# Will this change to a Trainium2 kernel pass its check?

The kernel runs 3 model parts in a row (dcn, ernie, nllbd) on the 8 cores of one Trainium2 chip. It is written with Tile and Bass and kept as a source tree under src/, which a build step joins into one file. The check builds it, runs it in the instruction-level simulator with the race detector on, and compares the outputs with a reference. The source before the change passes.

## The change

~~~diff
--- a/src/common/kernel.py
+++ b/src/common/kernel.py
@@ -1,7 +1,7 @@
 class Kernel:
     def __init__(self, tc, ins, outs):
         self.tc, self.nc, self.ins, self.outs = tc, tc.nc, ins, outs
-        self.arena = self.stream = self.exchange = self.consts = None
+        self.arena = self.stream = self.exchange = self.pipes = None
         self.live = {}
     def new(self, name):
         tile = self.live[name] = self.arena.sb(name)
--- a/src/common/matmul.py
+++ b/src/common/matmul.py
@@ -4,7 +4,7 @@
     return w.rearrange("p k (m c) -> p k m c", c=128)
 def strided(w, n):
     return w.rearrange("p k (c m) -> p k m c", m=n)
-def project(k, accs, ms, parts, column=0, first=True, last=True):
+def project(k, accs, ms, parts, column=0, first=True, last=True, filled=None):
     nc = k.nc
     steps = [(w, w0 + kt, x, kt) for w, w0, x, n in parts for kt in range(n)]
     groups, at = [], 0
@@ -14,13 +14,16 @@
     for g, group in enumerate(groups):
         for m in ms:
             for i, (w, row, x, kt) in enumerate(group):
-                nc.tensor.matmul(
+                stop = last and g == len(groups) - 1 and i == len(group) - 1 and accs.closes_bank(m)
+                mm = nc.tensor.matmul(
                     accs(m),
                     lhsT=w[:, row, column + m],
                     rhs=x[:, kt],
                     start=first and g + i == 0 and accs.opens_bank(m),
-                    stop=last and g == len(groups) - 1 and i == len(group) - 1 and accs.closes_bank(m),
+                    stop=stop,
                 )
+                if stop and filled:
+                    filled(mm)
 class Accumulators:
     def __init__(self, k, banks, width, blocks, name="acc", used=None):
         per = 512 // width
@@ -30,6 +33,8 @@
         self.per, self.tiles = per, [k.arena.bank(b, (128, per, width), F32, name=name) for b in banks[:need]]
     def opens_bank(self, m):
         return m % self.per == 0
+    def bank(self, m):
+        return m // self.per
     def closes_bank(self, m):
         return m % self.per == self.per - 1 or m == self.blocks - 1
     def __call__(self, m):
--- /dev/null
+++ b/src/common/pipeline.py
@@ -0,0 +1,30 @@
+from contextlib import contextmanager
+from src.common.matmul import project
+NAMES = ("filled", "half", "other", "written")
+class Pipes:
+    def __init__(self, tc):
+        self.sets = [{n: tc.alloc_semaphore(f"{n}{i}") for n in NAMES} for i in range(2)]
+        self.turn = 0
+    def next(self):
+        self.turn += 1
+        return self.sets[self.turn % 2]
+class Unit:
+    def __init__(self, k, sems):
+        self.k, self.sems, self.counts = k, sems, dict.fromkeys(NAMES, 0)
+    def product(self, acc, ms, parts, column=0):
+        project(self.k, acc, ms, parts, column=column, filled=lambda mm: self.signal(mm, "filled"))
+    def signal(self, instruction, name):
+        self.counts[name] += 1
+        instruction.then_inc(self.sems[name], 1)
+    def wait(self, engine, name, count):
+        engine.wait_ge(self.sems[name], count)
+@contextmanager
+def unit(k, tiles):
+    done = {}
+    u = Unit(k, k.pipes.next())
+    with k.tc.tile_critical(done=done):
+        yield u
+        for name, count in u.counts.items():
+            if count:
+                done[(u.sems[name], count)] = list(tiles) if name == "written" else []
+
--- a/src/dcn/cross.py
+++ b/src/dcn/cross.py
@@ -1,5 +1,6 @@
 from concourse import mybir
-from src.common.matmul import Accumulators, project, strided
+from src.common.matmul import Accumulators, strided
+from src.common.pipeline import unit
 from src.dcn import config as c
 ALU = mybir.AluOpType
 def layer(k, i, banks):
@@ -7,12 +8,18 @@
     first, xo, xp = k["dcn.x0o"], k[f"dcn.x{i}o"], k[f"dcn.x{i}p"]
     w = [strided(t[:], c.KT) for t in k.stream.both(f"dcn.c{i}")]
     acc = Accumulators(k, banks, c.ROWS, c.KT)
-    project(k, acc, range(c.KT), [(w[0], 0, xo, c.KT), (w[1], 0, xp, c.KT)])
-    out = k.new(f"dcn.x{i + 1}o")
-    for m in range(c.KT):
-        tmp = k.tmp[:, m % 2, :]
-        nc.vector.scalar_tensor_tensor(tmp, acc(m), v.col(f"c{i}", m), first[:, m, :], op0=ALU.add, op1=ALU.mult)
-        nc.vector.tensor_tensor(out[:, m, :], tmp, xo[:, m, :], op=ALU.add)
+    out, tmp = k.new(f"dcn.x{i + 1}o"), k.new("dcn.tmp")
+    with unit(k, [out, tmp, *acc.tiles]) as u:
+        u.product(acc, range(c.KT), [(w[0], 0, xo, c.KT), (w[1], 0, xp, c.KT)])
+        for m in range(c.KT):
+            u.wait(nc.vector, "filled", acc.bank(m) + 1)
+            gated = nc.vector.scalar_tensor_tensor(
+                tmp[:, m, :], acc(m), v.col(f"c{i}", m), first[:, m, :], op0=ALU.add, op1=ALU.mult
+            )
+            u.signal(gated, "half")
+        for m in range(c.KT):
+            u.wait(nc.vector, "half", m + 1)
+            u.signal(nc.vector.tensor_tensor(out[:, m, :], tmp[:, m, :], xo[:, m, :], op=ALU.add), "written")
     k.stream.release(f"dcn.c{i}.0", f"dcn.c{i}.1")
     if i < 2:
         k.exchange.swap([(k[f"dcn.x{i + 1}p"][:], out[:])])
--- a/src/dcn/deep.py
+++ b/src/dcn/deep.py
@@ -1,31 +1,31 @@
 from concourse import mybir
 from src.common.matmul import Accumulators, project, strided
+from src.common.pipeline import unit
 from src.dcn import config as c
 ACT = mybir.ActivationFunctionType
-def _relu(k, acc, out, at, n, bias):
-    for m in range(n):
-        k.nc.scalar.activation(out[:, at + m, :], acc(m), ACT.Relu, bias=k.dcn_vec.col(bias, at + m))
+def _layer(k, acc, parts, column, out, bias):
+    with unit(k, [out, *acc.tiles]) as u:
+        u.product(acc, range(acc.blocks), parts, column)
+        for m in range(acc.blocks):
+            u.wait(k.nc.scalar, "filled", acc.bank(m) + 1)
+            at = column + m
+            relu = k.nc.scalar.activation(out[:, at, :], acc(m), ACT.Relu, bias=k.dcn_vec.col(bias, at))
+            u.signal(relu, "written")
 def first(k, i, banks):
     out = k["dcn.h1o"] if i else k.new("dcn.h1o")
     w = [strided(t[:], 2 * c.KT) for t in k.stream.both("dcn.d1")]
     acc = Accumulators(k, banks, c.ROWS, c.KT)
-    project(k, acc, range(c.KT), [(w[0], 0, k["dcn.x0o"], c.KT), (w[1], 0, k["dcn.x0p"], c.KT)], column=i * c.KT)
-    _relu(k, acc, out, i * c.KT, c.KT, "d1")
+    _layer(k, acc, [(w[0], 0, k["dcn.x0o"], c.KT), (w[1], 0, k["dcn.x0p"], c.KT)], i * c.KT, out, "d1")
     if i:
         k.stream.release("dcn.d1.0", "dcn.d1.1")
     at = slice(i * c.KT, (i + 1) * c.KT)
     k.exchange.swap([(k["dcn.h1p"][:, at], out[:, at])])
-def second(k, i, bank, between=None):
+def second(k, i, bank):
     out = k["dcn.h2o"] if i else k.new("dcn.h2o")
     n = c.KT // 2
     w, peer = [strided(t[:], c.KT) for t in k.stream.both("dcn.d2")], k["dcn.h1p"]
     acc = Accumulators(k, [bank], c.ROWS, n)
-    for m in range(n):
-        parts = [(w[0], 0, k["dcn.h1o"], 8), (w[1], 0, peer, 4), (w[1], 4, peer[:, 4:], 4)]
-        project(k, acc, [m], parts, column=i * n)
-        if between and m == 0:
-            between()
-    _relu(k, acc, out, i * n, n, "d2")
+    _layer(k, acc, [(w[0], 0, k["dcn.h1o"], 8), (w[1], 0, peer, 4), (w[1], 4, peer[:, 4:], 4)], i * n, out, "d2")
     if i:
         k.stream.release("dcn.d2.0", "dcn.d2.1")
     at = slice(i * n, (i + 1) * n)
--- a/src/dcn/plan.py
+++ b/src/dcn/plan.py
@@ -20,7 +20,7 @@
     ("dcn.h1p", (128, 2 * c.KT, c.ROWS), BF16, "dcn.load", "dcn.d2"),
     ("dcn.h2o", BLOCK, BF16, "dcn.d2", "ernie.qkv"),
     ("dcn.h2p", BLOCK, BF16, "dcn.load", "dcn.d3"),
-    ("dcn.tmp", (128, 2, c.ROWS), BF16, "dcn.load", "dcn.d2"),
+    ("dcn.tmp", BLOCK, BF16, "dcn.load", "dcn.d2"),
     ("dcn.cen", BLOCK, BF16, "dcn.d2", "dcn.d3"),
     ("dcn.sq", BLOCK, BF16, "dcn.d2", "dcn.d2"),
     ("dcn.stat.o", (128, 2, c.ROWS), F32, "dcn.d2", "ernie.qkv"),
--- a/src/ernie/mlp.py
+++ b/src/ernie/mlp.py
@@ -1,6 +1,7 @@
 from concourse import mybir
 from src.common import norms
-from src.common.matmul import Accumulators, project, strided
+from src.common.matmul import Accumulators, strided
+from src.common.pipeline import unit
 from src.ernie import config as c
 ALU = mybir.AluOpType
 ACT = mybir.ActivationFunctionType
@@ -10,30 +11,38 @@
     weights = [strided(k.stream.get("ernie." + w)[:], c.MT) for w in ("gate", "up")]
     for turn, first in enumerate(range(0, c.MT, n)):
         accs = [Accumulators(k, [b], 512 // n, n, used=width) for b in pairs[turn % len(pairs)]]
-        for acc, w in zip(accs, weights):
-            project(k, acc, range(n), [(w, 0, gx, 2 * c.KT)], column=first)
-            yield
-        gate, value = (a.tiles[0][:, :, :width] for a in accs)
-        _join(k, gate, value, norms.over(k[name + ".r"][:], n), act[:, turn % 2], hid[:, first : first + n, :])
+        with unit(k, [hid, act, *(a.tiles[0] for a in accs)]) as u:
+            for acc, w in zip(accs, weights):
+                u.product(acc, range(n), [(w, 0, gx, 2 * c.KT)], column=first)
+            gate, value = (a.tiles[0][:, :, :width] for a in accs)
+            _join(k, u, gate, value, norms.over(k[name + ".r"][:], n), act[:, turn % 2], hid[:, first : first + n, :])
         yield
-def _join(k, gate, value, r, work, out):
-    g, s, u = (work[:, i] for i in range(3))
-    k.nc.vector.tensor_tensor(g, gate, r, op=ALU.mult)
-    k.nc.scalar.activation(s, g, ACT.Silu)
-    k.nc.vector.tensor_tensor(u, value, r, op=ALU.mult)
-    k.nc.vector.tensor_tensor(out, s, u, op=ALU.mult)
+def _join(k, u, gate, value, r, work, out):
+    vector, scalar = k.nc.vector, k.nc.scalar
+    g, s, v = (work[:, i] for i in range(3))
+    u.wait(vector, "filled", 1)
+    u.signal(vector.tensor_tensor(g, gate, r, op=ALU.mult), "half")
+    u.wait(scalar, "half", 1)
+    u.signal(scalar.activation(s, g, ACT.Silu), "other")
+    u.wait(vector, "filled", 2)
+    u.signal(vector.tensor_tensor(v, value, r, op=ALU.mult), "half")
+    u.wait(vector, "other", 1)
+    u.wait(vector, "half", 2)
+    u.signal(vector.tensor_tensor(out, s, v, op=ALU.mult), "written")
 def down(k, part, banks, sent=None):
     nc, name, n = k.nc, part.name, part.n
     w = k.stream.get("ernie.down")[:].rearrange("p k (b c m) -> p b k m c", b=2, m=c.KT)
     hid, send, out, x, pp = k[name + ".hid"], k.new(name + ".part"), k.new(name + ".yo"), k[name + ".x1"], k[name + ".pp"]
     for half, use in enumerate(banks):
         acc = Accumulators(k, use, 512 // (c.KT // len(use)), c.KT, used=2 * n)
-        for m in range(c.KT):
-            project(k, acc, [m], [(w[:, half], 0, hid, c.MT)])
-            yield
-        for m in range(c.KT):
-            copy = nc.vector.tensor_copy if m % 2 else nc.scalar.copy
-            copy(send[:, half, :, m, :], acc(m).rearrange("p (a n) -> p a n", a=2))
+        with unit(k, [send, *acc.tiles]) as u:
+            u.product(acc, range(c.KT), [(w[:, half], 0, hid, c.MT)])
+            for b, filled in enumerate(acc.tiles):
+                engine, copy = (nc.vector, nc.vector.tensor_copy) if (b + half) % 2 else (nc.scalar, nc.scalar.copy)
+                blocks = slice(b * acc.per, (b + 1) * acc.per)
+                u.wait(engine, "filled", b + 1)
+                u.signal(copy(send[:, half, :, blocks], filled[:, :, : 2 * n].rearrange("p m (a n) -> p a m n", a=2)), "written")
+        yield
     k.exchange.die(pp[:], lambda rank, q: send[:, (rank ^ q) % 2, q // 2], (0, 1, 2, 3))
     if sent:
         sent()
--- a/src/schedule.py
+++ b/src/schedule.py
@@ -4,6 +4,7 @@
 from src.common.arena import Arena
 from src.common.exchange import Exchange
 from src.common.kernel import Kernel
+from src.common.pipeline import Pipes
 from src.common.spmd import Core
 from src.common.stream import CALM, SLOT, Stream
 from src.dcn import config as dcn_config
@@ -51,6 +52,7 @@
         me, other = Core(nc.sync), Core(nc.scalar)
         load.vectors(k, nc.scalar)
         load.fetch(k, load.tiles(k), me, nc.sync)
+        k.pipes = Pipes(tc)
         k.stream = Stream(tc, k.arena.sbuf_pool, k.arena.where["ring"], RING, nc.sync)
         dcn = dcn_plan.loads(ins, me)
         k.stream.follow(dcn[:6])
@@ -76,8 +78,8 @@
         steps(rest)
         store(k, 1, k.done2, k.y1, slice(192, 768))
         k.exchange.finish()
-FILL = {"mo": 3, "x1": 2, "pp": 3, "over": 4, "norm a": 2, "m0": 2, "y0": 3}
-FILL |= {"norm c": 4, "softmax 1": 3, "m1": 5, "y1": 5, "norm m": 4, "hid": 4, "y2": 1}
+FILL = {"mo": 3, "x1": 2, "pp": 3, "over": 4, "norm a": 2, "m0": 2, "y0": 2}
+FILL |= {"norm c": 1, "softmax 1": 1, "m1": 2, "y1": 1, "norm m": 1, "hid": 1, "y2": 1}
 def steps(work, n=None):
     for _ in work if n is None else range(n):
         if n is not None:
@@ -86,7 +88,6 @@
     warm.spin(k, 7, 36)
     load.turn(k)
     ernie_tables.fetch(k, other, k.nc.scalar)
-    k.tmp = k.new("dcn.tmp")
     k.dcn_vec.cast()
     k.dcn_vec.add("d3", "n", dcn_config.KT)
     cross.layer(k, 0, [0, 1])
@@ -99,7 +100,8 @@
     k.stream.follow(nllbd[:1] + ernie + nllbd[1:])
     deep.second(k, 0, 2)
     cross.layer(k, 2, [0, 1])
-    deep.second(k, 1, 3, lambda: norm.center(k, 6))
+    norm.center(k, 6)
+    deep.second(k, 1, 3)
     norm.variance(k, 7)
     last = deep.Third(k, [0, 1, 4, 5])
     last.own()
~~~

## Review

Nothing has been looked at so far beyond the change itself. The change wraps matmuls and their consumers in tile_critical blocks with hand-counted semaphores from two alternating sets. The question here is how src/schedule.py orders these units around streams, exchanges and the stepped work.

~~~text
$ cat -n src/schedule.py | sed -n '1,80p'
1	from contextlib import ExitStack
2	from concourse import mybir
3	from src.common import consts, norms, warm
4	from src.common.arena import Arena
5	from src.common.exchange import Exchange
6	from src.common.kernel import Kernel
7	from src.common.spmd import Core
8	from src.common.stream import CALM, SLOT, Stream
9	from src.dcn import config as dcn_config
10	from src.dcn import cross, deep, load, norm
11	from src.dcn import out as dcn_out
12	from src.dcn import plan as dcn_plan
13	from src.ernie import attention, mlp, oproj, qkv
14	from src.ernie import config as ernie_config
15	from src.ernie import out as ernie_out
16	from src.ernie import plan as ernie_plan
17	from src.ernie import tables as ernie_tables
18	from src.nllbd import config as nllbd_config
19	from src.nllbd import inputs, layer, memory
20	from src.nllbd import plan as nllbd_plan
21	from src.nllbd import tables as nllbd_tables
22	BF16 = mybir.dt.bfloat16
23	ET = mybir.EngineType
24	STAGES = [
25	    *("dcn.load", "dcn.c0", "dcn.d1", "dcn.c1", "dcn.d2", "dcn.d3", "ernie.qkv"),
26	    *("early.attn", "early.mlp", "nllbd.mem", "nllbd.run", "late.attn", "late.mlp"),
27	]
28	BESIDE = {
29	    "late.attn": {"early.attn", "early.mlp", "nllbd.mem", "nllbd.run"},
30	    "late.mlp": {"early.mlp", "nllbd.mem", "nllbd.run"},
31	}
32	RING = 27
33	def buffers():
34	    ring = [("ring", (128, RING * SLOT // 2), BF16, STAGES[0], STAGES[-1])]
35	    fixed = [(n, s, d, STAGES[0], STAGES[-1]) for n, s, d in consts.BUFFERS]
36	    return ring + fixed + dcn_plan.BUFFERS + ernie_plan.BUFFERS + nllbd_plan.BUFFERS
37	def shards():
38	    return dcn_config.shards() | ernie_config.shards() | nllbd_config.shards()
39	def run(tc, ins, outs):
40	    nc = tc.nc
41	    k = Kernel(tc, ins, outs)
42	    with ExitStack() as stack:
43	        k.arena = Arena(tc, STAGES, buffers(), BESIDE)
44	        k.arena.open(stack)
45	        k.y0 = nc.dram_tensor("y0_rank0", [1024, 1024], BF16)
46	        k.y1 = nc.dram_tensor("y1_rank0", [768, 1024], BF16)
47	        landing = dcn_plan.SHARED + ernie_plan.SHARED + nllbd_plan.SHARED
48	        for name in landing:
49	            k.new(name)
50	        shared = [k[n][:] for n in landing] + [k.y0[:, :], k.y1[:, :]]
51	        me, other = Core(nc.sync), Core(nc.scalar)
52	        load.vectors(k, nc.scalar)
53	        load.fetch(k, load.tiles(k), me, nc.sync)
54	        k.stream = Stream(tc, k.arena.sbuf_pool, k.arena.where["ring"], RING, nc.sync)
55	        dcn = dcn_plan.loads(ins, me)
56	        k.stream.follow(dcn[:6])
57	        k.stream.depth = CALM
58	        k.stream.follow(dcn[6:])
59	        consts.build(k)
60	        k.exchange = stack.enter_context(Exchange(tc, sems=48, shared=shared))
61	        norms.load_tables(k)
62	        stages(k, me, other)
63	def stages(k, me, other):
64	    with k.tc.manual_schedule(engines={ET.PE, ET.Activation, ET.DVE, ET.Pool, ET.SP}):
65	        first_layer(k, me, other)
66	        early, late = ernie_config.EARLY, ernie_config.LATE
67	        qkv.own(k)
68	        qkv.peer(k)
69	        steps(k.memory)
70	        k.stream.release("nllbd.memory")
71	        attention.values(k, 0)
72	        rest = other_work(k, late)
73	        fill = lambda gap: steps(rest, FILL.get(gap, 0))
74	        front(k, early, fill)
75	        layer.run(k, [4, 5, 6, 7], fill, lambda: stored_early(k))
76	        steps(rest)
77	        store(k, 1, k.done2, k.y1, slice(192, 768))
78	        k.exchange.finish()
79	FILL = {"mo": 3, "x1": 2, "pp": 3, "over": 4, "norm a": 2, "m0": 2, "y0": 3}
80	FILL |= {"norm c": 4, "softmax 1": 3, "m1": 5, "y1": 5, "norm m": 4, "hid": 4, "y2": 1}
~~~

The change edits the second half of src/schedule.py as well, including FILL and the order of norm.center. The question is what the start and the rest of the schedule do with k.tmp and with the steps generator.

~~~text
$ cat -n src/schedule.py | sed -n '79,158p'
79	FILL = {"mo": 3, "x1": 2, "pp": 3, "over": 4, "norm a": 2, "m0": 2, "y0": 3}
80	FILL |= {"norm c": 4, "softmax 1": 3, "m1": 5, "y1": 5, "norm m": 4, "hid": 4, "y2": 1}
81	def steps(work, n=None):
82	    for _ in work if n is None else range(n):
83	        if n is not None:
84	            next(work, None)
85	def first_layer(k, me, other):
86	    warm.spin(k, 7, 36)
87	    load.turn(k)
88	    ernie_tables.fetch(k, other, k.nc.scalar)
89	    k.tmp = k.new("dcn.tmp")
90	    k.dcn_vec.cast()
91	    k.dcn_vec.add("d3", "n", dcn_config.KT)
92	    cross.layer(k, 0, [0, 1])
93	    deep.first(k, 0, [2, 3])
94	    deep.first(k, 1, [4, 5])
95	    nllbd_tables.fetch(k, k.nc.scalar)
96	    cross.layer(k, 1, [0, 1])
97	    ernie, nllbd = ernie_plan.loads(k.ins, me), nllbd_plan.loads(k.ins, me)
98	    memory.fetch(k, k.nc.sync)
99	    k.stream.follow(nllbd[:1] + ernie + nllbd[1:])
100	    deep.second(k, 0, 2)
101	    cross.layer(k, 2, [0, 1])
102	    deep.second(k, 1, 3, lambda: norm.center(k, 6))
103	    norm.variance(k, 7)
104	    last = deep.Third(k, [0, 1, 4, 5])
105	    last.own()
106	    k.nllbd_vec.cast()
107	    nllbd_tables.mask(k)
108	    k.memory = memory.run(k, [2, 3])
109	    steps(k.memory, 8)
110	    ernie_tables.build(k, 6)
111	    norm.finish(k)
112	    last.peer()
113	    warm.spin(k, 7, 40)
114	    norm.output(k, last.acc)
115	def other_work(k, part):
116	    yield from attention.Attention(k, part, [0, 1], [2], [3]).steps()
117	    yield from oproj.run(k, part, [0, 1])
118	    norms.load_tables(k)
119	    oproj.peer(k, part, 2)
120	    yield
121	    yield from mlp.up(k, part, [(2, 3), (0, 1)])
122	    yield from mlp.down(k, part, [[0, 1, 2, 3]] * 2)
123	    ernie_out.turn(k, part, [0, 1])
124	    k.done2 = ernie_out.send(k, part)
125	    k.stream.release(*("ernie." + n for n in ("o", "gate", "up", "down")))
126	    yield
127	def store(k, i, done, gathered, rows):
128	    body = lambda: k.nc.sync.dma_start(out=k.outs[i][rows, :], in_=gathered[rows, :])
129	    k.exchange.on_rank0([(*done, gathered[:, :])], [ET.SP], body)
130	def stored_early(k):
131	    store(k, 0, k.done0, k.y0, slice(0, 1024))
132	    store(k, 1, k.done1, k.y1, slice(0, 192))
133	def front(k, part, fill):
134	    steps(attention.Attention(k, part, [4, 5], [6], [7]).steps())
135	    fill("mo")
136	    steps(oproj.run(k, part, [4]))
137	    fill("x1")
138	    oproj.peer(k, part, 5)
139	    steps(mlp.up(k, part, [(6, 7), (4, 5)]))
140	    steps(mlp.down(k, part, [[6], [7]], lambda: fill("pp")))
141	    ernie_out.turn(k, part, [4])
142	    inputs.hand_over(k, k[part.name + ".out0"])
143	    k.done1 = ernie_out.send(k, part)
144	    steps(dcn_out.send(k, [6, 7]))
~~~

The schedule runs other_work in steps between front and layer parts, all under manual_schedule. The contract of tile_critical and its done argument decides what orders the new units. The question here is which pages in docs describe tile_critical and done.

~~~text
$ grep -rnE 'tile_critical|done=' docs
(library or docs, not printed)
~~~

The docs search pointed to the page 02-tile.md, lines 118 to 160. The question is what done= guarantees about entry, counts, shared semaphores and tiles that are left out.

~~~text
$ cat -n docs/trainium-docs/programming-models/02-tile.md | sed -n '114,172p'
(library or docs, not printed)
~~~

The page says an entry counts from the section start, a left-out tensor that the context writes keeps the drains, and listed tiles finish at their value. The units list no weights or inputs. The question is how stream.py's get, both and release place and free the weight slots, since the weights are read in the units but not listed.

~~~text
$ cat -n src/common/stream.py | sed -n '1,80p'
1	import math
2	from concourse import mybir
3	from src.common.spmd import span
4	SLOT = 4 * 1024
5	PIECE, FAST, CALM, SEMS = 2048, 8, 4, 20
6	def pieces(dst, src):
7	    rows, width = dst.shape[1], 2 * math.prod(dst.shape[2:])
8	    n = max(1, PIECE // width)
9	    for at in range(0, rows, n):
10	        to = min(at + n, rows)
11	        yield dst[:, at:to], src[:, at:to]
12	def fetch(tc, engine, sem, moves, tiles):
13	    with tc.tile_critical(done={(sem, 16 * len(moves)): tiles}):
14	        for dst, src in moves:
15	            engine.dma_start(out=dst, in_=src).then_inc(sem, 16)
16	class Load:
17	    def __init__(self, name, shape, parts):
18	        self.name, self.shape, self.parts = name, shape, parts
19	        self.slots = -(-2 * math.prod(shape) // SLOT)
20	class Stream:
21	    def __init__(self, tc, pool, base, slots, engine):
22	        self.tc, self.pool, self.base, self.n, self.engine = tc, pool, base, slots, engine
23	        self.sems = [tc.alloc_semaphore(f"move{i}") for i in range(SEMS)]
24	        self.loads, self.cursor, self.moves, self.depth = [], 0, 0, FAST
25	        self.owner = [None] * slots
26	        self.tiles = {}
27	    def take(self, load):
28	        at = self.cursor if self.cursor + load.slots <= self.n else 0
29	        if any(self.owner[at : at + load.slots]):
30	            return None
31	        self.owner[at : at + load.slots] = [load.name] * load.slots
32	        self.cursor = (at + load.slots) % self.n
33	        name, dtype = "w_" + load.name.replace(".", "_"), mybir.dt.bfloat16
34	        self.tiles[load.name] = self.pool.tile([128, *load.shape], dtype, name=name, offset=self.base + at * SLOT)
35	        return self.tiles[load.name]
36	    def issue(self, load, tile):
37	        moves = [piece for view, src in load.parts for piece in pieces(view(tile), src)]
38	        assert len(moves) + self.depth <= SEMS, load.name
39	        done = {(self.sems[(self.moves + i) % SEMS], 16): [tile] for i in range(len(moves))}
40	        with self.tc.tile_critical(done=done):
41	            for i, (dst, src) in enumerate(moves):
42	                turn, at = divmod(self.moves + i - self.depth, SEMS)
43	                if turn >= 0:
44	                    self.engine.wait_ge(self.sems[at], 16 if i >= self.depth else 16 * (turn + 1))
45	                self.engine.dma_start(out=dst, in_=src).then_inc(self.sems[(self.moves + i) % SEMS], 16)
46	        self.moves += len(moves)
47	    def follow(self, loads):
48	        self.loads += loads
49	        self.pump()
50	    def pump(self):
51	        while self.loads and (tile := self.take(self.loads[0])) is not None:
52	            self.issue(self.loads.pop(0), tile)
53	    def get(self, name):
54	        assert name in self.tiles, f"{name} is not loaded: the ring is too small or out of order"
55	        return self.tiles[name]
56	    def both(self, name):
57	        return self.get(name + ".0"), self.get(name + ".1")
58	    def release(self, *names):
59	        for name in names:
60	            assert name in self.owner, name
61	            self.owner = [None if o == name else o for o in self.owner]
62	        self.pump()
63	def packed(w, n):
64	    return w.rearrange("(p k) c -> p k c", k=n)
65	def halves(name, core, w, half):
66	    n = half // 128
67	    for i, start in enumerate(core.halves(half)):
68	        yield Load(f"{name}.{i}", (n, w.shape[1]), [(lambda t: t[:], packed(w[span(start, half), :], n))])
~~~

The diff of matmul.py adds a filled callback at each stop matmul. The question is how project orders its groups and how Accumulators defines per, tiles and the slice that a call returns.

~~~text
$ cat -n src/common/matmul.py | sed -n '1,45p'
1	from concourse import mybir
2	F32 = mybir.dt.float32
3	def blocked(w):
4	    return w.rearrange("p k (m c) -> p k m c", c=128)
5	def strided(w, n):
6	    return w.rearrange("p k (c m) -> p k m c", m=n)
7	def project(k, accs, ms, parts, column=0, first=True, last=True):
8	    nc = k.nc
9	    steps = [(w, w0 + kt, x, kt) for w, w0, x, n in parts for kt in range(n)]
10	    groups, at = [], 0
11	    for *_, n in parts:
12	        groups.append(steps[at : at + n])
13	        at += n
14	    for g, group in enumerate(groups):
15	        for m in ms:
16	            for i, (w, row, x, kt) in enumerate(group):
17	                nc.tensor.matmul(
18	                    accs(m),
19	                    lhsT=w[:, row, column + m],
20	                    rhs=x[:, kt],
21	                    start=first and g + i == 0 and accs.opens_bank(m),
22	                    stop=last and g == len(groups) - 1 and i == len(group) - 1 and accs.closes_bank(m),
23	                )
24	class Accumulators:
25	    def __init__(self, k, banks, width, blocks, name="acc", used=None):
26	        per = 512 // width
27	        need = -(-blocks // per)
28	        self.blocks, self.used = blocks, used or width
29	        assert need <= len(banks), (blocks, banks)
30	        self.per, self.tiles = per, [k.arena.bank(b, (128, per, width), F32, name=name) for b in banks[:need]]
31	    def opens_bank(self, m):
32	        return m % self.per == 0
33	    def closes_bank(self, m):
34	        return m % self.per == self.per - 1 or m == self.blocks - 1
35	    def __call__(self, m):
36	        return self.tiles[m // self.per][:, m % self.per, : self.used]
~~~

The diff of ernie/mlp.py rewrites up and down as units with _join waiting on half, other and filled. The question is what the old loops, the tiles and the yields look like in the whole file.

~~~text
$ cat -n src/ernie/mlp.py | sed -n '1,50p'
1	from concourse import mybir
2	from src.common import norms
3	from src.common.matmul import Accumulators, project, strided
4	from src.ernie import config as c
5	ALU = mybir.AluOpType
6	ACT = mybir.ActivationFunctionType
7	def up(k, part, pairs):
8	    name, n, width = part.name, part.group, 2 * part.n
9	    hid, act, gx = k.new(name + ".hid"), k.new(name + ".act"), k[name + ".gx"][:].rearrange("p b a n -> p b (a n)")
10	    weights = [strided(k.stream.get("ernie." + w)[:], c.MT) for w in ("gate", "up")]
11	    for turn, first in enumerate(range(0, c.MT, n)):
12	        accs = [Accumulators(k, [b], 512 // n, n, used=width) for b in pairs[turn % len(pairs)]]
13	        for acc, w in zip(accs, weights):
14	            project(k, acc, range(n), [(w, 0, gx, 2 * c.KT)], column=first)
15	            yield
16	        gate, value = (a.tiles[0][:, :, :width] for a in accs)
17	        _join(k, gate, value, norms.over(k[name + ".r"][:], n), act[:, turn % 2], hid[:, first : first + n, :])
18	        yield
19	def _join(k, gate, value, r, work, out):
20	    g, s, u = (work[:, i] for i in range(3))
21	    k.nc.vector.tensor_tensor(g, gate, r, op=ALU.mult)
22	    k.nc.scalar.activation(s, g, ACT.Silu)
23	    k.nc.vector.tensor_tensor(u, value, r, op=ALU.mult)
24	    k.nc.vector.tensor_tensor(out, s, u, op=ALU.mult)
25	def down(k, part, banks, sent=None):
26	    nc, name, n = k.nc, part.name, part.n
27	    w = k.stream.get("ernie.down")[:].rearrange("p k (b c m) -> p b k m c", b=2, m=c.KT)
28	    hid, send, out, x, pp = k[name + ".hid"], k.new(name + ".part"), k.new(name + ".yo"), k[name + ".x1"], k[name + ".pp"]
29	    for half, use in enumerate(banks):
30	        acc = Accumulators(k, use, 512 // (c.KT // len(use)), c.KT, used=2 * n)
31	        for m in range(c.KT):
32	            project(k, acc, [m], [(w[:, half], 0, hid, c.MT)])
33	            yield
34	        for m in range(c.KT):
35	            copy = nc.vector.tensor_copy if m % 2 else nc.scalar.copy
36	            copy(send[:, half, :, m, :], acc(m).rearrange("p (a n) -> p a n", a=2))
37	    k.exchange.die(pp[:], lambda rank, q: send[:, (rank ^ q) % 2, q // 2], (0, 1, 2, 3))
38	    if sent:
39	        sent()
40	    yield
41	    nc.vector.tensor_tensor(pp[:, 0:2], pp[:, 0:2], pp[:, 2:4], op=ALU.add)
42	    nc.vector.tensor_tensor(x[:], x[:], pp[:, 1], op=ALU.add)
43	    nc.vector.tensor_tensor(out[:], x[:], pp[:, 0], op=ALU.add)
~~~

The fewer steps of other_work may starve the stream. The question is how the weight loads of ernie's plan are ordered.

~~~text
$ cat -n src/ernie/plan.py | sed -n '1,80p'
1	from concourse import mybir
2	from src.common.stream import Load, halves, packed
3	from src.common.spmd import span
4	from src.ernie import config as c
5	F32, BF16 = mybir.dt.float32, mybir.dt.bfloat16
6	BOTH = (128, 2 * c.KT, c.TOK)
7	QKV, ATTN = "ernie.qkv", "late.attn"
8	BUFFERS = [
9	    ("ernie.vec.raw", (128, 16), BF16, "dcn.load", "dcn.d3"),
10	    ("ernie.vec.cols", (128, 16), F32, "dcn.load", "late.mlp"),
11	    ("ernie.tab.n", (c.TILE, 4, c.DIM // 2), BF16, "dcn.load", "dcn.d3"),
12	    ("ernie.tab.d", (c.TILE, 4, c.DIM), BF16, "dcn.load", "dcn.d3"),
13	    ("ernie.tab", (128, 2, c.TOK), BF16, "dcn.load", QKV),
14	    ("ernie.tabr", (128, 2, c.TOK), F32, QKV, QKV),
15	    ("ernie.turn", (128, 128), BF16, "dcn.load", QKV),
16	    ("ernie.tq", (128, 2), F32, "dcn.load", "dcn.d3"),
17	    ("ernie.tk", (128, 4, c.KEYS), F32, "dcn.load", "dcn.d3"),
18	    ("ernie.mask", (128, 2, 4, c.KEYS), BF16, "dcn.load", ATTN),
19	    ("ernie.sq", BOTH, BF16, QKV, QKV),
20	    ("ernie.r", (128, c.TOK), F32, QKV, QKV),
21	    ("ernie.gx", BOTH, BF16, QKV, QKV),
22	    ("ernie.kv", (128, 2, c.TOK), BF16, QKV, "late.mlp"),
23	    ("ernie.qs", (128, 2, 2, c.TOK), BF16, QKV, QKV),
24	    ("ernie.rope", (128, 2, 2, 2, c.TOK), BF16, QKV, QKV),
25	    ("ernie.kvall", (128, 4, 2, c.TOK), BF16, "dcn.load", ATTN),
26	    ("ernie.vt", (128, c.KEY_TILES, 4, c.KEYS), BF16, QKV, QKV),
27	    ("ernie.v", (128, c.KEY_TILES, c.DIM), BF16, QKV, ATTN),
28	    ("ernie.q", (128, c.UNITS, c.HEADS, c.ROWS), BF16, QKV, ATTN),
29	    ("ernie.st", (128, c.UNITS, 2), F32, QKV, ATTN),
30	    ("ernie.tops", (128, c.UNITS, 2, 2), F32, QKV, ATTN),
31	]
32	SHARED = ["ernie.kvall"]
33	def part_buffers(part):
34	    n, tiles, name = part.n, part.units[0] // 2 + 1, part.name
35	    block = (128, c.KT, n)
36	    attn, rest = name + ".attn", name + ".mlp"
37	    own = [
38	        ("p", (128, 3, tiles, 128), BF16, attn, attn),
39	        ("pt", (128, 2, tiles, 128), BF16, attn, attn),
40	        ("mo", (128, c.HEADS, n), BF16, attn, rest),
41	        ("x1", block, F32, rest, rest),
42	        ("x1o", block, BF16, rest, rest),
43	        ("gx", (128, 2 * c.KT, 2, n), BF16, rest, rest),
44	        ("sq", (128, 2 * c.KT, 2, n), BF16, rest, rest),
45	        ("r", (128, 2 * n), F32, rest, rest),
46	        ("act", (128, 2, 3, part.group, 2 * n), BF16, rest, rest),
47	        ("hid", (128, c.MT, 2 * n), BF16, rest, rest),
48	        ("part", (128, 2, 2, c.KT, n), BF16, rest, rest),
49	        ("yo", block, BF16, rest, rest),
50	        *((f"out{i}", (rows, c.HALF), BF16, rest, rest) for i, rows in enumerate(part.tiles)),
51	    ]
52	    landing = [("mp", (128, c.HEADS, n), BF16), ("x1p", (128, 3, c.KT, n), BF16), ("pp", (128, 4, c.KT, n), BF16)]
53	    own += [(s, shape, d, "dcn.load", rest) for s, shape, d in landing]
54	    return [(f"{name}.{s}", *spec) for s, *spec in own]
55	BUFFERS += part_buffers(c.EARLY) + part_buffers(c.LATE)
56	SHARED += [f"{p.name}.{s}" for p in (c.EARLY, c.LATE) for s in ("mp", "x1p", "pp")]
57	def loads(ins, core):
58	    w = {n: ins[f"ernie_w_{n}"] for n in ("q", "k", "v", "o", "gate", "up", "down")}
59	    own_first = list(enumerate(core.halves(c.HALF)))
60	    def rows(n, start):
61	        return packed(w[n][span(start, c.HALF), :], c.KT)
62	    kv = [(lambda t, h=h, i=i: t[:, h, i], rows(n, start)) for h, start in own_first for i, n in enumerate(("k", "v"))]
63	    out = [Load("ernie.kv", (2, 2, c.KT, c.DIM), kv), *halves("ernie.q", core, w["q"], c.HALF)]
64	    heads = [
65	        (lambda t, h=h: t[:, h * c.HEADS : (h + 1) * c.HEADS], w["o"][span(start, 1024), :].rearrange("(k p) n -> p k n", p=128))
66	        for h, start in enumerate(core.halves(1024))
67	    ]
68	    out.append(Load("ernie.o", (2 * c.HEADS, c.HALF), heads))
69	    for n in ("gate", "up"):
70	        parts = [(lambda t, h=h: t[:, h * c.KT : (h + 1) * c.KT], rows(n, start)) for h, start in own_first]
71	        out.append(Load("ernie." + n, (2 * c.KT, c.HIDDEN), parts))
72	    return out + [Load("ernie.down", (c.MT, 1024), [(lambda t: t[:], packed(w["down"], c.MT))])]
~~~

The change moves norm.center ahead of deep.second(1). The question is what norm.center reads, which bank it uses, and whether it touches h2 or dcn.tmp.

~~~text
$ cat -n src/dcn/norm.py | sed -n '1,60p'
1	from concourse import mybir
2	from src.common import norms
3	from src.dcn import config as c
4	ALU = mybir.AluOpType
5	ACT = mybir.ActivationFunctionType
6	def center(k, bank):
7	    nc, x = k.nc, k["dcn.x3o"]
8	    own, send, cen, sq = (k.new("dcn." + n) for n in ("stat.o", "stat.s", "cen", "sq"))
9	    ps = norms.column_sums(k, bank, [x[:]], c.ROWS)
10	    nc.scalar.activation(own[:, 0, :], ps[:], ACT.Identity, scale=-1.0 / c.HALF)
11	    nc.vector.tensor_tensor(cen[:], x[:], norms.over(own[:, 0, :], c.KT), op=ALU.add)
12	    nc.vector.tensor_tensor(sq[:], cen[:], cen[:], op=ALU.mult)
13	    nc.scalar.activation(send[:, 0, :], ps[:], ACT.Identity, scale=1.0 / c.HALF)
14	def variance(k, bank):
15	    ps = norms.column_sums(k, bank, [k["dcn.sq"][:]], c.ROWS)
16	    own, send = k["dcn.stat.o"], k["dcn.stat.s"]
17	    k.nc.scalar.activation(send[:, 1, :], ps[:], ACT.Identity, scale=1.0 / c.HALF)
18	    k.exchange.swap([(k["dcn.stat.p"][:], send[:])])
19	    k.nc.scalar.activation(own[:, 1, :], ps[:], ACT.Identity, scale=1.0 / c.HALF)
20	def finish(k):
21	    nc, v = k.nc, k.dcn_vec
22	    both, ab = k.new("dcn.small"), k.new("dcn.ab")
23	    nc.vector.tensor_tensor(both[:, 0:2, :], k["dcn.stat.o"][:], k["dcn.stat.p"][:], op=ALU.add)
24	    d, var, sq = (both[:, i, :] for i in range(3))
25	    nc.vector.scalar_tensor_tensor(sq, d, 0.5, d, op0=ALU.mult, op1=ALU.mult)
26	    nc.vector.tensor_tensor(var, var, sq, op=ALU.add)
27	    norms.rstd(k, sq, var, c.EPS, scale=0.5, out=ab[:, 0, :])
28	    nc.vector.scalar_tensor_tensor(ab[:, 1, :], d, -0.5, ab[:, 0, :], op0=ALU.mult, op1=ALU.mult)
29	    t, out = k.new("dcn.t"), k.new("dcn.work")
30	    half = c.KT // 2
31	    for h in range(2):
32	        blocks = slice(h * half, (h + 1) * half)
33	        for op, i in ((ALU.mult, 0), (ALU.add, 1)):
34	            nc.vector.tensor_tensor(t[:, blocks], (t if i else k["dcn.cen"])[:, blocks], norms.over(ab[:, i, :], half), op=op)
35	        for m in range(h * half, (h + 1) * half):
36	            nc.scalar.activation(out[:, m, :], t[:, m, :], ACT.Identity, scale=v.col("g", m), bias=v.col("d3", m))
37	def output(k, acc):
38	    out, t = k.new("dcn.yo"), k["dcn.work"]
39	    for m in range(c.KT):
40	        k.nc.vector.tensor_tensor(out[:, m, :], acc(m), t[:, m, :], op=ALU.add)
41	    k.exchange.swap([(k["dcn.yp"][:, m, :], out[:, m, c.LEAD :]) for m in range(c.KT)])
~~~

The stream question needs the nllbd load sizes. The question is which loads follow ernie.down and how many slots of 4096 bytes they take.

~~~text
$ cat -n src/nllbd/plan.py | sed -n '40,60p'
40	    ("nllbd.out", WIDE, BF16, RUN, RUN),
41	]
42	LANDING = [
43	    *((f"nllbd.m{i}", ALL, BF16, "dcn.load", RUN) for i in range(2)),
44	    *((f"nllbd.y{i}", (c.POS, 8, c.OWN), BF16, "dcn.load", RUN) for i in range(3)),
45	    ("nllbd.hall", (128, 8, 4 * c.POS), BF16, "dcn.load", RUN),
46	]
47	BUFFERS += LANDING
48	SHARED = ["nllbd.take", *(name for name, *_ in LANDING)]
49	def loads(ins, core):
50	    w = {n: ins["nllbd_w_" + n] for names in (*SMALL.values(), ("up", "down")) for n in names}
51	    rows = {n: packed(a, c.KT) for n, a in w.items()}
52	    for n in ("o", "co"):
53	        rows[n] = w[n].rearrange("(k p) n -> p k n", p=128)
54	    rows["down"] = w["down"].rearrange("(r p b) n -> p r b n", r=8, b=4)
55	    def several(load):
56	        parts = [(lambda t, i=i: t[:, i], rows[n]) for i, n in enumerate(SMALL[load])]
57	        return Load("nllbd." + load, (len(parts), 8, 128), parts)
58	    up = Load("nllbd.up", (8, c.HIDDEN), [(lambda t: t[:], rows["up"])])
59	    down = Load("nllbd.down", (8, 4, 128), [(lambda t, r=r: t[:, r], rows["down"][:, r]) for r in range(8)])
60	    return [several("memory"), several("small"), up, down]
~~~

The late mlp units sit in a generator that is stepped between nllbd layer parts. The question is which banks and tiles layer.run uses, whether it shares any with other_work, and when stored_early is placed.

~~~text
$ cat -n src/nllbd/layer.py | sed -n '1,30p'
1	from src.common import warm
2	from src.nllbd import attention, inputs, mlp, proj
3	from src.nllbd import config as c
4	def run(k, banks, fill, halfway):
5	    attention.buffers(k)
6	    x0, x1, x2, out = k["nllbd.take"], k.new("nllbd.x1"), k.new("nllbd.x2"), k.new("nllbd.out")
7	    fill("over")
8	    inputs.norm(k, x0, "a", banks[2:4], fill)
9	    attention.own(k, banks, fill)
10	    fill("m0")
11	    proj.output(k, 0, proj.small(k, "o"), k["nllbd.m0"], "b_o", x0, x1, banks[0], fill)
12	    inputs.norm(k, x1, "c", banks[2:4], fill)
13	    attention.cross(k, banks, fill)
14	    fill("m1")
15	    halfway()
16	    proj.output(k, 1, proj.small(k, "co"), k["nllbd.m1"], "b_co", x1, x2, banks[0], fill)
17	    k.stream.release("nllbd.small")
18	    inputs.norm(k, x2, "m", banks[2:4], fill)
19	    hidden = mlp.up(k, banks[0])
20	    fill("hid")
21	    warm.spin(k, banks[2], 30)
22	    proj.output(k, 2, k.stream.get("nllbd.down")[:].rearrange("p r b n -> p (r b) n"), hidden, "b_down", x2, out, banks[1], fill)
23	    k.stream.release("nllbd.down")
24	    rows = k.outs[2].rearrange("(i j) f -> j i f", j=2)
25	    for j in range(2):
26	        k.nc.sync.dma_start(out=rows[j], in_=out[j * c.PART : (j + 1) * c.PART, :])
~~~

The loads take 3, 2 and 2 slots for small, up and down. The layer's units of work use banks 4 to 7 and fill at named points. No printed line gave dcn's ROWS or KT. The question is what src/dcn/config.py sets, which fixes how many banks each Accumulators of deep and cross spans.

~~~text
$ cat -n src/dcn/config.py | sed -n '1,25p'
1	from src.common.spmd import span
2	ROWS = 256
3	LEAD = 64
4	NEXT = 96
5	STRIDE = 4
6	HALF = 512
7	KT = HALF // 128
8	EPS = 1e-5
9	def shards():
10	    cols = (None, "hbm")
11	    out = {f"dcn_w_{n}": cols for n in ("c0", "c1", "c2", "d1", "d2", "d3")}
12	    out |= {f"dcn_b_{n}": ("hbm",) for n in ("c0", "c1", "c2", "d1", "d2", "d3", "n")}
13	    out["dcn_g_n"] = ("hbm",)
14	    return out
15	def row_tiles(pair):
16	    yield LEAD, 0, pair * LEAD, 1, 0
17	    for i in range(2):
18	        yield NEXT, LEAD + i * NEXT, 256 + i * NEXT * STRIDE, STRIDE, pair
19	def rows_of(view, tile, cols):
20	    n, _, first, step, at = tile
21	    if step == 1:
22	        return view[span(first, n), cols]
23	    return view.rearrange("(n s) f -> n s f", s=step)[first // step : first // step + n, span(at, 1), cols].rearrange(
24	        "n o f -> n (o f)"
25	    )
~~~

dcn ROWS is 256, so a bank holds two blocks. Left open: the SBUF placement, and the read-only left-out tiles beyond the rule at 02-tile.md line 160. The question is whether the changed kernel passes.

## Verdict

1. The change puts matmuls and consumers of cross.layer, deep.first, deep.second, mlp.up and mlp.down into tile_critical bodies with hand counts. Tile's own waits ordered them before.
2. Inside a body: project finishes banks in order, and the stop matmul signals. Consumers in cross and deep wait for bank(m)+1, in down for b+1, in _join for filled 1 (gate) and 2 (value). cross waits half m+1 before reading tmp. _join waits half 1, other 1 and half 2 before its reads. Closed.
3. Shared sets: counts start at entry, and an increment waits for the previous section's count (02-tile.md 147, 157). In late down, vector and scalar both add to written, but its one listed value is the total 4. Closed.
4. Ring slots: weights are read but unlisted, then released (stream.py 58-62). Line 160 keeps the drains for left-out tensors that the context writes; written also follows all the matmuls. Likely closed; this weighs most.
5. Bank and tile reuse: accumulators, out, tmp, act, hid and send are listed. No yield lies inside a unit. Late up and down use banks 0-3, layer.run 4-7. Closed.
6. FILL: fewer steps delay the release of ernie.o, gate, up and down, but the nllbd loads likely fit in the ring without it. norm.center reads x3o, made before it, and uses bank 6.
7. dcn.tmp grows to a BLOCK. The placement was not computed: open, likely harmless.

Forecast: passes.

## The check

~~~text
tile_stack_dcn_ernie_nllbd.py: 39 modules, 1471 lines
Relative error of output 0 in the simulator: 4.282e-03
Relative error of output 1 in the simulator: 5.280e-03
Relative error of output 2 in the simulator: 6.239e-03
1 passed
~~~

## What the pass rests on

The changed kernel passed with relative errors 4.282e-03, 5.280e-03 and 6.239e-03. In _join the wait on other 1 is the one edge in the body from the scalar engine's Silu back to the vector engine. The question is whether the race detector reports the product when that wait is gone.

In _join of src/ernie/mlp.py the wait of the vector engine for other 1 orders the last product, which reads s, behind the scalar engine's Silu, which writes s. Tile adds no waits between the instructions of the body, and half 2 and filled 2 come from the vector and tensor engines, so neither covers Silu. Without the wait nothing orders the write and the read of s. Silu likely ends in time while the second product of the matmuls runs, so the bytes are likely right and the race detector should report a data race.

~~~diff
--- a/src/ernie/mlp.py
+++ b/src/ernie/mlp.py
@@ -26,7 +26,6 @@
     u.signal(scalar.activation(s, g, ACT.Silu), "other")
     u.wait(vector, "filled", 2)
     u.signal(vector.tensor_tensor(v, value, r, op=ALU.mult), "half")
-    u.wait(vector, "other", 1)
     u.wait(vector, "half", 2)
     u.signal(vector.tensor_tensor(out, s, v, op=ALU.mult), "written")
 def down(k, part, banks, sent=None):
~~~

The build succeeds and the simulator stops with RaceCondition, a data race on the early.act tile between the scalar engine's Silu write and the vector engine's read in the last tensor_tensor of _join.

~~~text
tile_stack_dcn_ernie_nllbd.py: 39 modules, 1470 lines
E   concourse.bass_interp.WorkerRaceCondition: Worker process crashed during simulation: 1 (exit code 1), 4 (exit code 1), 5 (exit code 1), 6 (exit code 1), 7 (exit code 1), 8 (exit code 1)
E   Worker 1 raised bass_rust.RaceCondition: Single-core race (core 0)
E   READ(early_act_3073) without proper synchronization with prior op WRITE(early_act_3073) which is Activation instruction #95, but this READ is only synchronized with Activation instructions through #94.
E   Prior Instruction I-3129 : ACT Activation wait:S[half0]>=9 out=[dt.bfloat16@early_act_3073_set+288:[[1728, 128], [1, 288]]] in=[dt.bfloat16@early_act_3073_set:[[1728, 128], [1, 288]], 0, 1, 0] func=ActivationFunctionType.Silu  update:S[other0]++1 layer=timed_kernel
E   Current Instruction I-3133 : DVE TensorTensor wait:S[half0]>=10 out=[dt.bfloat16@early_hid_3072_set:[[576, 128], [1, 288]]] in=[dt.bfloat16@early_act_3073_set+288:[[1728, 128], [1, 288]], dt.bfloat16@early_act_3073_set+576:[[1728, 128], [1, 288]]] op=AluOpType.mult  update:S[written0]++1 layer=timed_kernel
E   Prior WRITE AP: PhysicalAccessPattern(ap=[[1728, 128], [1, 288]], offset=288, dtype=dt.bfloat16, dynamic_ap_info=None, memref='early_act_3073', memsetref='early_act_3073_set', shape_register=None, bass_ap=None)
E   Current READ AP: PhysicalAccessPattern(ap=[[1728, 128], [1, 288]], offset=288, dtype=dt.bfloat16, dynamic_ap_info=None, memref='early_act_3073', memsetref='early_act_3073_set', shape_register=None, bass_ap=None)
E   Shadow view of prior WRITE:1210
E   Shadow view of current READ:1210
E   Prior Instruction Traceback:
E     File "test_sim_stack_dcn_ernie_nllbd.py", line 1161, in test_tile_stack_dcn_ernie_nllbd
E       _rtest()
E     File "test_sim_stack_dcn_ernie_nllbd.py", line 867, in test_tile_stack_dcn_ernie_nllbd
E       _ret = tile_stack_dcn_ernie_nllbd_kernel(tc, ins, outs)
E     File "src/main.py:5, in tile_stack_dcn_ernie_nllbd_kernel
E       schedule__run(tc, ins, outs)
E     File "src/schedule.py:64, in schedule__run
E       schedule__stages(k, me, other)
E     File "src/schedule.py:76, in schedule__stages
E       schedule__front(k, early, fill)
E     File "src/schedule.py:141, in schedule__front
E       schedule__steps(ernie_mlp__up(k, part, [(6, 7), (4, 5)]))
E     File "src/schedule.py:84, in schedule__steps
E       for _ in work if n is None else range(n):
E     File "src/ernie/mlp.py:18, in ernie_mlp__up
E       ernie_mlp___join(k, u, gate, value, common_norms__over(k[name + ".r"][:], n), act[:, turn % 2], hid[:, first : first + n, :])
E     File "src/ernie/mlp.py:26, in ernie_mlp___join
E       u.signal(scalar.activation(s, g, ernie_mlp__ACT.Silu), "other")
E   Current Instruction Traceback:
E     File "test_sim_stack_dcn_ernie_nllbd.py", line 1161, in test_tile_stack_dcn_ernie_nllbd
E       _rtest()
E     File "test_sim_stack_dcn_ernie_nllbd.py", line 867, in test_tile_stack_dcn_ernie_nllbd
E       _ret = tile_stack_dcn_ernie_nllbd_kernel(tc, ins, outs)
E     File "src/main.py:5, in tile_stack_dcn_ernie_nllbd_kernel
E       schedule__run(tc, ins, outs)
E     File "src/schedule.py:64, in schedule__run
E       schedule__stages(k, me, other)
E     File "src/schedule.py:76, in schedule__stages
E       schedule__front(k, early, fill)
E     File "src/schedule.py:141, in schedule__front
...
E     File "src/ernie/mlp.py:30, in ernie_mlp___join
E       u.signal(vector.tensor_tensor(out, s, v, op=ernie_mlp__ALU.mult), "written")
E   caused by RuntimeError: in instruction I-3133: OpDebugInfo(OpDebugInfoData { op_name: None, tensorizer_id: None, filename: Some("tile_stack_dcn_ernie_nllbd.py"), lineno: Some(769), bass_funcname: Some("ernie_mlp___join"), kernel_name: Some("test_tile_stack_dcn_ernie_nllbd:timed_kernel"), 
E   (The other workers' errors are in this exception's `raised`, and on stderr.)
1 failed
~~~

## Why

In _join of src/ernie/mlp.py, the scalar engine's Silu writes s, a slice of the act tile, and signals other; the vector engine waits for other 1 before the last product reads s. With that wait the check passed. With only that wait removed, the run stopped with RaceCondition: the read of early_act was synchronized with Activation instructions through #94, while Silu was #95. The remaining wait on half0 counts the vector engine's own signals. The runs do not isolate the other waits, the alternating semaphore sets, the unlisted weight tiles, the larger dcn.tmp, the moved norm.center or the new FILL counts. The kernel held with the last product ordered behind Silu, by Tile before the change and by the wait on other after it, and failed with neither.

Read before the verdict: src/schedule.py:1-80, src/schedule.py:79-158, docs/trainium-docs/programming-models/02-tile.md:114-172, src/common/stream.py:1-80, src/common/matmul.py:1-45, src/ernie/mlp.py:1-50, src/ernie/plan.py:1-80, src/dcn/norm.py:1-60, src/nllbd/plan.py:40-60, src/nllbd/layer.py:1-30, src/dcn/config.py:1-25.
